# Will this change to a Trainium2 kernel pass its check?

The kernel runs 3 model parts in a row (siglip, confl, internlm) on the 8 cores of one Trainium2 chip. It is written with Tile and Bass and kept as a source tree under src/, which a build step joins into one file. The check builds it, runs it in the instruction-level simulator with the race detector on, and compares the outputs with a reference. The source before the change passes.

## The change

~~~diff
--- a/src/common/attn.py
+++ b/src/common/attn.py
@@ -1,5 +1,5 @@
 from concourse import mybir
-from src.common.order import aps, banks, sems
+from src.common.order import aps, banks, busy, sems
 OP, AF, AX = mybir.AluOpType, mybir.ActivationFunctionType, mybir.AxisListType
 def on_dve(i):
     return i + 1 - (i + 1) // 4
@@ -66,9 +66,10 @@
                 op = nc.vector.tensor_tensor(out, ps[lo:hi, :, 0:dh], part, OP.mult)
             op.then_inc(mo, 1)
     done = {
+        (pv, 2 * len(groups)): aps(PT, v, e.c.ones_b) + banks(e, 4, 5, 6, 7),
         (ss, 8): aps(*tensors["qk"]) + banks(e, 0, 1), (tt, 8): aps(P, e.c.ident_b) + banks(e, 2, 3), (mx, 8): aps(tensors["small"]) + banks(e, 0, 1),
         (pp, 8): aps(P, tensors["small"]) + banks(e, 0, 1), (ev, 6): aps(PT) + banks(e, 2, 3), (ea, 2): aps(PT) + banks(e, 2, 3),
-        (pv, 2 * len(groups)): aps(PT, v) + banks(e, 4, 5, 6, 7), (mo, 6 * len(groups)): aps(tensors["small"], *tensors["send"]) + banks(e, 4, 5, 6, 7),
+        (mo, 6 * len(groups)): aps(tensors["small"], *tensors["send"]) + banks(e, 4, 5, 6, 7),
         **tensors["fill"],
     }
     with e.tc.tile_critical(done=done):
@@ -82,6 +83,7 @@
             turn(i)
             if i + 2 < 8:
                 score(i + 2)
+                busy(e, 7, 2)
             if i >= 1 and (i - 1) % 4 == 3:
                 empty(i - 1)
             if i % 4 != 3:
--- a/src/common/exchange.py
+++ b/src/common/exchange.py
@@ -4,10 +4,10 @@
     def _sem(self):
         self.used += 1
         return self.cc.sems[self.used - 1]
-    def gather(self, every, mine):
+    def gather(self, every, mine, hold=False):
         sem = self._sem()
         inc = self.cc.remote_dma_broadcast_einops(every, mine, remote_sem=sem, repeat="R p f -> S p R f")
-        self.cc.wait_inc(sem, inc, acquire=[every])
+        self.cc.wait_inc(sem, inc, acquire=[every], block_collective=hold)
     def scatter(self, recv, send):
         sem = self._sem()
         inc = self.cc.remote_dma_broadcast_einops(
--- a/src/common/norm.py
+++ b/src/common/norm.py
@@ -5,15 +5,15 @@
     return row.unsqueeze(1).to_broadcast([128, K, W])
 def spread(cols, W):
     return cols.unsqueeze(2).to_broadcast([128, cols.shape[1], W])
-def ln_columns(e, x, xm, K, W, gain, bias, eps, outs, t, bank, used, after, spare=None):
+def ln_columns(e, x, xm, K, W, gain, bias, eps, outs, t, bank, used, after, spare=None, dve_only=False):
     nc, c, A = e.nc, e.c, e.A
     pe, dv, ac = sems(e, "pe", "dv", "ac")
     D, cut = K * 128, K // 2
     half = ((0, cut), (cut, K))
     cen, cb, sq, rs = t.cen[:, 0:K, 0:W], t.cb[:, 0:K, 0:W], t.sq[:, 0:K, 0:W], c.rs[:, 0:W]
     mean, var = A.f32(bank[0], W), A.f32(bank[1], W)
-    on_dve = [2, (K - cut + 1) // 2]
-    on_act = [cut - 2, K - cut - on_dve[1]]
+    on_dve = [cut, K - cut] if dve_only else [2, (K - cut + 1) // 2]
+    on_act = [cut - on_dve[0], K - cut - on_dve[1]]
     nd, na = 5 + sum(on_dve), 4 + sum(on_act)
     done = {
         (pe, 1): aps(c.ones_b, *used["x"]) + banks(e, bank[0]),
@@ -21,9 +21,12 @@
         (dv, 2): aps(*used["x"]) + banks(e, bank[0]),
         (dv, 4 + on_dve[0]): aps(*used["out"][0]), (dv, nd): aps(t.cen, t.cb, c.rs, *used["out"][1], *used["cols"]),
         (ac, 3): aps(t.sq, c.eps) + banks(e, bank[1]),
-        (ac, 3 + on_act[0]): aps(*used["out"][0]), (ac, na - 1): aps(t.cen, t.cb, c.rs, *used["out"][1], *used["cols"]),
         (ac, na): aps(c.scrap),
     }
+    done[(ac, 3)] += aps(t.cen, c.rs)
+    if not dve_only:
+        done[(ac, 3 + on_act[0])] = aps(*used["out"][0])
+        done[(ac, na - 1)] = aps(t.cb, *used["out"][1], *used["cols"])
     if spare is not None:
         done[(pe, 3)] = banks(e, spare)
     with e.tc.tile_critical(done=done):
@@ -53,7 +56,8 @@
             nc.vector.tensor_tensor(cb[:, a:b, :], cen[:, a:b, :], over(rs, b - a, W), OP.mult).then_inc(dv, 1)
             n += 1
             nc.vector.wait_ge(dv, n)
-            nc.scalar.wait_ge(dv, n)
+            if not dve_only:
+                nc.scalar.wait_ge(dv, n)
             for k in range(a, b):
                 o, g, bb = outs[i][:, k - a, :], gain[:, k : k + 1], bias[:, k : k + 1]
                 if k - a < on_dve[i]:
--- a/src/confl/conv.py
+++ b/src/confl/conv.py
@@ -25,8 +25,8 @@
                     for k in range(K):
                         h = (s.hw0, s.hw1)[k // 4][:, k % 4, :]
                         nc.tensor.matmul(ps[:, j, :], lhsT=(s.pw1a, s.pw1b)[k // 4][:, k % 4, m * 128 : (m + 1) * 128], rhs=h, start=k == 0, stop=False)
-                    pick = e.c.ident_b[0:16, m : m + 1].to_broadcast([16, WW])
-                    op = nc.tensor.matmul(ps[:, j, :], lhsT=s.rows2[0:16, :], rhs=pick, start=False, stop=True)
+                    pick = e.c.ident_b[:, m : m + 1].to_broadcast([128, WW])
+                    op = nc.tensor.matmul(ps[:, j, :], lhsT=s.rows2[:], rhs=pick, start=False, stop=True)
                 op.then_inc(pe, 1)
             sig = s.sig[:, 4 * g : 4 * g + 4, :]
             nc.scalar.wait_ge(pe, 2 * g + 1)
@@ -58,7 +58,7 @@
     nc, s = e.nc, e.cf
     nc.gpsimd.tensor_tensor(s.xb[:], s.xa[:, :, PAD : PAD + W], norm.spread(vec(s, "b_pw2"), W), OP.add)
     used = {"x": [s.cv, s.xm], "out": [[s.hn0], [s.hn1]], "cols": [s.cols]}
-    norm.ln_columns(e, s.cv, s.xm, K, W, vec(s, "g_dw"), vec(s, "b_dw"), 1, [s.hn0, s.hn1], s, [4, 5], used, AF.Silu, spare=6)
+    norm.ln_columns(e, s.cv, s.xm, K, W, vec(s, "g_dw"), vec(s, "b_dw"), 1, [s.hn0, s.hn1], s, [4, 5], used, AF.Silu, spare=6, dve_only=True)
     for i, hn in enumerate((s.hn0, s.hn1)):
         nc.scalar.activation(s.us[:, 4 * i : 4 * i + 4, :], hn[:], AF.Silu)
     used = {"src": [s.us], "x": [s.xb], "cols": [], "out": [s.xf], "copy": [s.xm]}
--- a/src/confl/load.py
+++ b/src/confl/load.py
@@ -7,6 +7,7 @@
 def rows(e):
     s, i = e.cf, e.ins
     e.stream.rows(s.rows, [(i["confl_" + n][:], 8, 128) for n in VEC])
+    e.nc.gpsimd.memset(s.rows2[:], 0.0)
     e.stream.rows(s.rows2, [(i["confl_" + n][:], r, 128) for n, r in VEC2])
     e.stream.load(s.rows3, [(s.rows3[0:120, :], i["confl_taps"].rearrange("j (k p) -> (j k) p", p=128))])
     e.stream.load(s.cst, [(s.cst[:, n, :, :], i["confl_" + c].rearrange("(t p) f -> p t f", p=128)) for n, c in enumerate(("cos", "sin"))])
--- a/src/confl/out.py
+++ b/src/confl/out.py
@@ -7,9 +7,13 @@
     s = e.cf
     used = {"x": [s.xf, s.xm], "out": [[s.yT], [s.yT]], "cols": [s.cols]}
     outs = [s.yT[:, 0:4, :], s.yT[:, 4:8, :]]
-    norm.ln_columns(e, s.xf, s.xm, K, W, vec(s, "g_out"), vec(s, "b_out"), 1, outs, s, [1, 2], used, AF.Exp)
+    norm.ln_columns(e, s.xf, s.xm, K, W, vec(s, "g_out"), vec(s, "b_out"), 1, outs, s, [1, 2], used, AF.Sqrt)
+    e.X.gather(s.zall[:], s.yT[:].rearrange("p k t -> p (k t)"), hold=True)
+def turned(e):
+    s = e.cf
     proj.back(e, s.yT, K, W, s.yn, [5], {"src": s.yT, "out": s.yn})
-    e.X.gather(s.yall[:], s.yn[:])
+def gather(e):
+    e.X.gather(e.cf.yall[:], e.cf.yn[:])
 def store(e):
     e.nc.sync.dma_start(out=e.outs[1].rearrange("(r p) f -> p r f", p=64), in_=e.cf.yall[:])
 
--- a/src/confl/plan.py
+++ b/src/confl/plan.py
@@ -64,6 +64,7 @@
     "hw1": (ACT + 25664, [128, 4, WW], BF),
     "yT": (ACT + 31744, [128, K, W], BF),
     "yn": (ACT + 48416, [64, 1024], BF),
-    "yall": (MID, [64, 8, 1024], BF),
+    "zall": (MID, [128, 8, K * W], BF),
+    "yall": (MID + 8192, [64, 8, 1024], BF),
 }
 
--- a/src/internlm/load.py
+++ b/src/internlm/load.py
@@ -1,19 +1,15 @@
+from src.common import consts
 from src.common.stream import blocks
-def gains(e):
-    s = e.il
-    e.stream.load(s.g16, [(s.g16[:, 8 * h : 8 * h + 8], e.ins["internlm_g_a"][1024 * h : 1024 * h + 1024].rearrange("(p j) -> p j", j=8)) for h in range(2)])
-    e.nc.gpsimd.tensor_copy(s.cols[:], s.g16[:])
+def rows(e):
+    e.stream.rows(e.il.rows, [(e.ins["internlm_g_a"][:], 16, 128)])
+def vectors(e):
+    consts.columns(e, 6, e.il.cols, e.il.rows, 16)
 def angles(e):
     s = e.il
     e.stream.whole(*[(t, e.ins["internlm_" + n][:, :].to_broadcast([128, 64])) for n, t in (("cos", s.cos), ("sin", s.sin))])
 def weights_qkv(e):
     s, i = e.il, e.ins
-    parts = []
-    for n, a, w in (("q", 0, 256), ("k", 256, 128), ("v", 384, 128)):
-        for half in range(2):
-            src = i["internlm_w_" + n][1024 * half : 1024 * half + 1024, :].rearrange("(p j) f -> p j f", j=8)
-            parts.append((s.wqkv[:, 8 * half : 8 * half + 8, a : a + w], src))
-    e.stream.load(s.wqkv, parts)
+    e.stream.load(s.wqkv, [(s.wqkv[:, :, a : a + w], blocks(i["internlm_w_" + n])) for n, a, w in (("q", 0, 256), ("k", 256, 128), ("v", 384, 128))])
 def weights_out(e):
     e.stream.whole((e.il.wo, blocks(e.ins["internlm_w_o"])))
 
--- a/src/internlm/plan.py
+++ b/src/internlm/plan.py
@@ -1,18 +1,16 @@
 from src.common.arena import ACT, BF, CONST, F32, KT, MID, W_A, W_B, W_C
-W_B_FREE = MID + 16384
 PLAN = {
-    "g16": (W_A + 49408, [128, 16], BF),
+    "rows": (MID + 11520, [128, 128], BF),
     "cols": (CONST + 5952, [128, 16], F32),
-    "cos": (W_A + 49152, [128, 64], BF),
-    "sin": (W_A + 49280, [128, 64], BF),
+    "cos": (CONST + 1824, [128, 64], BF),
+    "sin": (CONST + 1952, [128, 64], BF),
     "wqkv": (W_A + 32768, [128, 16, 512], BF),
     "wo": (W_C + 16384, [128, 16, 256], BF),
     **{f"KT{c}": (KT + 2048 * c, [128, 8, 128], BF) for c in range(16)},
     **{f"V{c}": (W_A + 8192 * c, [128, 32, 128], BF) for c in range(4)},
-    "xn": (ACT, [64, 2, 1024], BF),
+    "z": (ACT, [128, 8, 128], BF),
+    "sq": (ACT + 2048, [128, 8, 128], BF),
     "small": (ACT + 4096, [128, 128], F32),
-    "hT0": (ACT + 4608, [128, 4, 128], BF),
-    "hT1": (ACT + 5632, [128, 4, 128], BF),
     "qr": (ACT + 8704, [128, 3, 128], F32),
     "t1": (ACT + 10240, [128, 3, 128], F32),
     "t2": (ACT + 11776, [128, 3, 128], F32),
@@ -28,7 +26,7 @@
     "xres": (ACT + 22784, [128, 1024], BF),
     "y2": (ACT + 24832, [128, 256], BF),
     "yall": (W_B + 4096, [128, 8, 256], BF),
-    **{f"w{k}": (W_B_FREE + 1024 * k, [128, 512], BF) for k in range(8)},
-    "tmp": (W_B_FREE + 8192, [128, 2, 512], F32),
+    **{f"w{k}": (W_B + 8192 + 1024 * k, [128, 512], BF) for k in range(8)},
+    "tmp": (MID + 24576, [128, 2, 512], F32),
 }
 
--- a/src/internlm/qkv.py
+++ b/src/internlm/qkv.py
@@ -1,7 +1,6 @@
 from concourse import mybir
-from src.common.order import aps, banks, sems
-from src.internlm.config import EPS
-OP, AF = mybir.AluOpType, mybir.ActivationFunctionType
+from src.common.order import aps, banks, sems, table
+OP, AF, AX = mybir.AluOpType, mybir.ActivationFunctionType, mybir.AxisListType
 def merge(e, blocks):
     nc, s, (dv,) = e.nc, e.il, sems(e, "dv")
     n = len(blocks)
@@ -11,71 +10,57 @@
             nc.vector.tensor_scalar(tmp, s.wqkv[:, 8 + k, :], s.cols[:, 8 + k : 9 + k], None, op0=OP.mult).then_inc(dv, 1)
             nc.vector.wait_ge(dv, 2 * i + 1)
             nc.vector.scalar_tensor_tensor(s.w[k][:], s.wqkv[:, k, :], s.cols[:, k : k + 1], tmp, op0=OP.mult, op1=OP.add).then_inc(dv, 1)
-def norm(e):
-    nc, s, A, y1 = e.nc, e.il, e.A, e.cf.yall
-    pe, dv, ac, po = sems(e, "pe", "dv", "ac", "po")
-    ssq = s.small[0:64, 0:2]
-    xn = s.xn[:].rearrange("p r (f j) -> p r f j", j=8)
-    done = {
-        (ac, 2): aps(y1), (ac, 3): aps(s.hT1, *s.stats) + banks(e, 1), (dv, 3): aps(y1, *s.stats), (dv, 4): aps(s.hT0) + banks(e, 0),
-        (po, 1): aps(e.c.mhalf, *s.stats), (pe, 2): aps(s.xn, e.c.ident_b) + banks(e, 0, 1),
-    }
-    with e.tc.tile_critical(done=done):
-        for r in range(2):
-            nc.scalar.activation(s.xn[:, r, :], y1[:, 6 + r, :], AF.Square, accum_out=ssq[:, r : r + 1]).then_inc(ac, 1)
-        nc.vector.wait_ge(ac, 2)
-        nc.vector.tensor_scalar(ssq, ssq, 1.0 / 1024, EPS, op0=OP.mult, op1=OP.add).then_inc(dv, 1)
-        nc.gpsimd.wait_ge(dv, 1)
-        nc.gpsimd.tensor_tensor(ssq, ssq, e.c.mhalf[0:64, 0:2], OP.pow).then_inc(po, 1)
-        nc.vector.wait_ge(po, 1)
-        for r in range(2):
-            nc.vector.tensor_scalar(s.xn[:, r, :], y1[:, 6 + r, :], ssq[:, r : r + 1], None, op0=OP.mult).then_inc(dv, 1)
-        for i, hT in enumerate((s.hT0, s.hT1)):
-            ps = A.bf(i, 4, 2, 64)
-            for r in range(2):
-                nc.tensor.wait_ge(dv, 2 + r)
-                for k in range(4):
-                    op = nc.tensor.transpose(ps[:, k, r, :], xn[:, r, :, 4 * i + k], e.c.ident_b[0:64, 0:64])
-            op.then_inc(pe, 1)
-        nc.vector.wait_ge(pe, 1)
-        nc.vector.tensor_copy(s.hT0[:], A.bf(0, 4, 128)).then_inc(dv, 1)
-        nc.scalar.wait_ge(pe, 2)
-        nc.scalar.copy(s.hT1[:], A.bf(1, 4, 128)).then_inc(ac, 1)
 def residual(e):
     s = e.il
     for r in range(2):
         e.nc.sync.dma_start(out=s.xres[64 * r : 64 * r + 64, :], in_=e.cf.yall[:, 6 + r, :])
 def qkv(e):
-    nc, s, A = e.nc, e.il, e.A
+    nc, s, A, z = e.nc, e.il, e.A, e.cf.zall
     pe, dv, ac = sems(e, "pe", "dv", "ac")
-    new = s.small[:, 8:10]
+    new, rs = s.small[:, 8:10], s.small[:, 0:1]
     done = {
-        (pe, 3): aps(s.hT0, s.hT1, *s.w, s.qr, e.c.ident_f) + banks(e, 2, 3, 4), (ac, 1): aps(s.vb) + banks(e, 3),
-        (dv, 5): aps(s.qT, s.t2, s.cos, s.sin) + banks(e, 2, 4), (dv, 7): aps(s.qr, s.t1, *s.stats),
+        (pe, 4): aps(s.z, s.sq, *s.w, s.qr, e.c.ones_b, e.c.ident_f) + banks(e, 0, 1, 2, 3), (dv, 1): aps(z),
+        (ac, 3): aps(s.z, s.sq, s.vb, e.c.eps, *s.stats) + banks(e, 1, 2), (ac, 4): aps(e.c.scrap),
+        (dv, 7): aps(s.qT, s.t2, s.cos, s.sin) + banks(e, 0, 3), (dv, 9): aps(s.z, s.qr, s.t1, *s.stats),
     }
     with e.tc.tile_critical(done=done):
-        for bank, a, b in ((2, 0, 384), (3, 384, 512)):
+        nc.vector.tensor_copy(s.z[:].rearrange("p k (r t) -> p k r t", r=2), z[:, 6:8, :].rearrange("p r (k t) -> p k r t", k=8)).then_inc(dv, 1)
+        nc.scalar.wait_ge(dv, 1)
+        nc.scalar.activation(s.sq[:], s.z[:], AF.Square).then_inc(ac, 1)
+        nc.tensor.wait_ge(dv, 1)
+        for bank, a, b in ((0, 0, 384), (2, 0, 0), (1, 384, 512)):
+            if bank == 2:
+                nc.tensor.wait_ge(ac, 1)
             for k in range(8):
-                hT = (s.hT0, s.hT1)[k // 4][:, k % 4, :]
-                op = nc.tensor.matmul(A.f32(bank, b - a), lhsT=hT, rhs=s.w[k][:, a:b], start=k == 0, stop=k == 7)
+                if bank == 2:
+                    op = nc.tensor.matmul(A.f32(2, 1), lhsT=s.sq[:, k, :], rhs=e.c.ones_b[:, 0:1], start=k == 0, stop=k == 7)
+                else:
+                    op = nc.tensor.matmul(A.f32(bank, b - a), lhsT=s.z[:, k, :], rhs=s.w[k][:, a:b], start=k == 0, stop=k == 7)
             op.then_inc(pe, 1)
         nc.scalar.wait_ge(pe, 2)
-        nc.scalar.copy(s.vb[:], A.f32(3, 128)).then_inc(ac, 1)
-        raw = A.f32(2, 3, 2, 64)
+        nc.scalar.activation(rs, A.f32(2, 1), AF.Sqrt, bias=e.c.eps[:, 0:1], scale=1.0 / 1024).then_inc(ac, 1)
+        nc.vector.wait_ge(ac, 2)
+        nc.vector.reciprocal(rs, rs).then_inc(dv, 1)
+        nc.vector.wait_ge(dv, 2)
+        nc.scalar.wait_ge(dv, 2)
+        nc.scalar.wait_ge(pe, 3)
+        nc.scalar.activation(s.vb[:], A.f32(1, 128), AF.Copy, scale=rs).then_inc(ac, 1)
+        table(e, AF.Exp).then_inc(ac, 1)
+        raw = A.f32(0, 6, 64)
         t1, t2, qr = (x[:].rearrange("p n (c f) -> p n c f", c=2) for x in (s.t1, s.t2, s.qr))
-        nc.vector.wait_ge(pe, 1)
-        for t, tab in ((t1, s.cos), (t2, s.sin)):
-            nc.vector.tensor_tensor(t, raw, tab[:].unsqueeze(1).unsqueeze(1).to_broadcast([128, 3, 2, 64]), OP.mult).then_inc(dv, 1)
-        nc.vector.wait_ge(dv, 2)
+        for t, tab in ((s.t1, s.cos), (s.t2, s.sin)):
+            halves, six = t[:].rearrange("p n (c f) -> p (n c) f", c=2), tab[:].unsqueeze(1).to_broadcast([128, 6, 64])
+            nc.vector.scalar_tensor_tensor(halves, raw, rs, six, op0=OP.mult, op1=OP.mult).then_inc(dv, 1)
+        nc.vector.wait_ge(dv, 4)
         nc.vector.tensor_tensor(qr[:, :, 0, :], t1[:, :, 0, :], t2[:, :, 1, :], OP.subtract).then_inc(dv, 1)
         nc.vector.tensor_tensor(qr[:, :, 1, :], t1[:, :, 1, :], t2[:, :, 0, :], OP.add).then_inc(dv, 1)
-        nc.tensor.wait_ge(dv, 4)
+        nc.tensor.wait_ge(dv, 6)
         for g in range(2):
-            op = nc.tensor.transpose(A.f32(4, 2, 128)[:, g, :], s.qr[:, g, :], e.c.ident_f[:])
+            op = nc.tensor.transpose(A.f32(3, 2, 128)[:, g, :], s.qr[:, g, :], e.c.ident_f[:])
         op.then_inc(pe, 1)
-        nc.vector.wait_ge(pe, 3)
-        nc.vector.tensor_copy(s.qT[:], A.f32(4, 2, 128)).then_inc(dv, 1)
+        nc.vector.wait_ge(pe, 4)
+        nc.vector.tensor_copy(s.qT[:], A.f32(3, 2, 128)).then_inc(dv, 1)
         nc.vector.tensor_tensor(s.t1[:, 0:2, :], s.qr[:, 0:2, :], s.qr[:, 2:3, :].to_broadcast([128, 2, 128]), OP.mult).then_inc(dv, 1)
-        nc.vector.wait_ge(dv, 6)
-        nc.vector.tensor_reduce(new, s.t1[:, 0:2, :], axis=mybir.AxisListType.X, op=OP.add).then_inc(dv, 1)
+        nc.vector.wait_ge(dv, 8)
+        nc.vector.tensor_reduce(new, s.t1[:, 0:2, :], axis=AX.X, op=OP.add).then_inc(dv, 1)
 
--- a/src/main.py
+++ b/src/main.py
@@ -22,7 +22,7 @@
     e.A = Arena(nc)
     e.c, e.sg, e.cf = e.A.place_all(consts.PLAN), e.A.place_all(SG_PLAN, "sg_"), e.A.place_all(CF_PLAN, "cf_")
     e.il = e.A.place_all(IL_PLAN, "il_")
-    arrivals = [getattr(s, n) for s in (e.sg, e.cf) for n in ("mixr", "hall0", "hall1", "rall", "recv0", "recv1", "recv2", "yall")] + [e.cf.halo, e.il.mall, e.il.yall]
+    arrivals = [getattr(s, n) for s in (e.sg, e.cf) for n in ("mixr", "hall0", "hall1", "rall", "recv0", "recv1", "recv2", "yall")] + [e.cf.halo, e.cf.zall, e.il.mall, e.il.yall]
     e.il.KT, e.il.V = [getattr(e.il, f"KT{c}") for c in range(16)], [getattr(e.il, f"V{c}") for c in range(4)]
     e.il.w = [getattr(e.il, f"w{k}") for k in range(8)]
     e.il.stats = [e.il.small]
@@ -31,7 +31,7 @@
     e.stream = Stream(e)
     with tc.manual_schedule():
         consts.build(e)
-        with tc.collective(replica_groups=[list(range(8))], shared_outs=[t[:] for t in arrivals], sems=29) as cc:
+        with tc.collective(replica_groups=[list(range(8))], shared_outs=[t[:] for t in arrivals], sems=30) as cc:
             e.X = Exchange(cc)
             run(e)
 
--- a/src/schedule.py
+++ b/src/schedule.py
@@ -5,10 +5,12 @@
 from src.siglip import attn as sg_attn, ffn as sg_ffn, load as sg_load, norm_in, proj as sg_proj, qkv as sg_qkv
 def siglip(e):
     sg_load.first(e)
+    keep_warm(e, 5, 14)
     norm_in.norm_in(e)
     sg_load.vectors(e)
     sg_load.weights(e)
     cf_load.rows(e)
+    il_load.rows(e)
     consts.edges(e)
     cf_load.weights_ffn1(e)
     sg_qkv.qkv(e)
@@ -18,33 +20,36 @@
     keep_warm(e, 6, 3)
     sg_proj.project(e)
     cf_load.vectors(e)
+    il_load.vectors(e)
     cf_load.rotary(e)
     cf_ffn.prepare(e, "f1", e.cf.f1up, 6)
     e.stream.after(e.sg.hall1)
     cf_load.weights_qkv(e)
     cache.load_values(e, range(0, 2))
+    cf_load.diagonals(e, range(0, 1))
     sg_ffn.up(e)
-    cf_load.diagonals(e, range(0, 4))
+    cf_load.diagonals(e, range(1, 2))
     sg_ffn.down(e)
     cf_qkv.prepare(e)
     sg_ffn.total(e)
 def confl(e):
     cf_ffn.norm_first(e)
+    cf_load.diagonals(e, range(2, 5))
     keep_warm(e, 7, 6)
     e.stream.after(e.cf.hall1)
     cf_load.weights_out(e)
-    cf_load.weights_pw1(e, 0)
+    il_load.angles(e)
     cf_ffn.first(e)
-    cf_load.diagonals(e, range(4, 8))
+    cf_load.diagonals(e, range(5, 8))
     keep_warm(e, 6, 8)
     cf_ffn.total(e)
     cf_qkv.halo(e)
     cf_qkv.normed(e)
     keep_warm(e, 7, 8)
     e.stream.after(e.cf.hall1)
+    cf_load.weights_pw1(e, 0)
     cf_load.weights_pw1(e, 1)
     cf_load.weights_pw2(e)
-    cache.load_keys(e, range(0, 8))
     cf_qkv.qkv(e)
     cf_attn.attention(e)
     cf_proj.window(e)
@@ -52,37 +57,39 @@
     cf_proj.project(e)
     e.stream.after(e.cf.mixr)
     cf_load.weights_ffn2(e)
+    cache.load_keys(e, range(0, 8))
+    conv.gate(e)
+    il_load.weights_qkv(e)
     cache.load_keys(e, range(8, 16))
-    conv.gate(e)
-    cache.load_values(e, range(2, 4))
-    il_load.gains(e)
-    il_load.angles(e)
-    il_load.weights_qkv(e)
     cf_ffn.prepare(e, "f2", e.cf.f2up, 0)
     conv.taps(e)
     conv.finish(e)
     e.pid_dve = e.nc.vector.partition_id()
     cf_ffn.norm_second(e)
     cache.turn_keys(e, range(0, 3))
+    e.stream.after(e.cf.hall1)
+    cache.load_values(e, range(2, 4))
     cf_ffn.second(e)
     cache.turn_keys(e, range(3, 7))
     il_qkv.merge(e, range(0, 4))
     cf_ffn.total(e)
-    il_load.weights_out(e)
     cf_out.output(e)
+    cf_out.turned(e)
     sg_ffn.turned(e)
-    cache.turn_keys(e, range(7, 13))
+    cache.turn_keys(e, range(7, 12))
     il_qkv.merge(e, range(4, 8))
 def internlm(e):
-    il_qkv.norm(e)
+    e.stream.after(e.cf.zall)
+    il_load.weights_out(e)
+    il_qkv.qkv(e)
+    cf_out.gather(e)
     sg_ffn.gather(e)
+    cache.turn_keys(e, range(12, 16))
+    il_attn.scores(e)
+    il_attn.mix(e)
     il_qkv.residual(e)
     cf_out.store(e)
     sg_ffn.store(e)
-    il_qkv.qkv(e)
-    cache.turn_keys(e, range(13, 16))
-    il_attn.scores(e)
-    il_attn.mix(e)
     il_out.output(e)
 def run(e):
     siglip(e)
~~~

## Review

The change moves internlm tiles, adds a gather of zall, drops a norm step and reorders loads. Which files does src/ hold, so that placement, stream and collective code can be found?

~~~text
$ wc -l src/*
    1 src/NAME
  206 src/build.py
   45 src/common/arena.py
   94 src/common/attn.py
   45 src/common/consts.py
   16 src/common/exchange.py
   71 src/common/ffn.py
   23 src/common/fold.py
   92 src/common/norm.py
   27 src/common/order.py
   56 src/common/proj.py
   27 src/common/stream.py
   34 src/confl/attn.py
   13 src/confl/config.py
   65 src/confl/conv.py
   38 src/confl/ffn.py
   59 src/confl/load.py
   14 src/confl/out.py
   68 src/confl/plan.py
   19 src/confl/proj.py
   55 src/confl/qkv.py
   69 src/internlm/attn.py
   28 src/internlm/cache.py
    6 src/internlm/config.py
   18 src/internlm/load.py
   13 src/internlm/out.py
   33 src/internlm/plan.py
   80 src/internlm/qkv.py
   36 src/main.py
   90 src/schedule.py
   48 src/siglip/attn.py
    7 src/siglip/config.py
   28 src/siglip/ffn.py
   23 src/siglip/load.py
   44 src/siglip/norm_in.py
   38 src/siglip/plan.py
   16 src/siglip/proj.py
   31 src/siglip/qkv.py
 1676 total
~~~

The listing placed the confl tiles in a 68-line plan. Which confl tiles lie in MID, W_A, W_B and W_C, and where?

~~~text
$ cat -n src/confl/plan.py | sed -n '1,68p'
1	from src.common.arena import ACT, BF, CONST, F32, MID, W_A, W_B, W_C
2	from src.confl.config import K, W, WW
3	PLAN = {
4	    "rows": (MID + 8448, [128, 128], BF),
5	    "rows2": (W_C + 22528, [128, 128], BF),
6	    "rows3": (MID + 8704, [128, 128], BF),
7	    "cst": (MID + 8960, [128, 2, 4, 32], BF),
8	    "rep": (MID + 9472, [128, 2, 4, 128], BF),
9	    "cols": (CONST + 2432, [128, 128], F32),
10	    "cols2": (CONST + 2944, [128, 36], F32),
11	    "b16": (CONST + 5664, [128, 128], BF),
12	    "taps": (CONST + 3104, [128, 120], F32),
13	    "cos": (CONST + 3584, [128, 512], BF),
14	    "sin": (CONST + 4608, [128, 512], BF),
15	    "f1up": (W_B, [128, K, 512], BF),
16	    "f1down": (W_B + 8192, [128, 4, 1024], BF),
17	    "wqkv": (W_C, [128, K, 384], BF),
18	    "wo": (W_C + 6144, [128, K, 1024], BF),
19	    "pw1a": (W_A + 16384, [128, 4, 2048], BF),
20	    "pw1b": (W_A + 32768, [128, 4, 2048], BF),
21	    "pw2": (W_B, [128, K, 1024], BF),
22	    "f2up": (W_C, [128, K, 512], BF),
23	    "f2down": (W_C + 8192, [128, 4, 1024], BF),
24	    **{f"diag{k}": (MID + 3840 * k, [128, 15, 128], BF) for k in range(8)},
25	    "xf": (ACT, [128, K, W], F32),
26	    "xb": (ACT + 2048, [128, K, W], F32),
27	    "cen": (ACT + 4096, [128, K, WW], F32),
28	    "sq": (ACT + 6592, [128, K, WW], BF),
29	    "h0": (ACT + 7840, [128, 4, W], BF),
30	    "h1": (ACT + 8352, [128, 4, W], BF),
31	    "hall0": (ACT + 9216, [128, 8, 4 * W], BF),
32	    "hall1": (ACT + 13312, [128, 8, 4 * W], BF),
33	    **{f"hid{m}": (ACT + 22528 + 1024 * m, [128, 512], BF) for m in range(4)},
34	    "rall": (ACT + 18432, [128, 8, W], F32),
35	    "xm": (ACT + 50464 - 32, [128, K, W], BF),
36	    "cb": (ACT + 51456, [128, K, W], BF),
37	    **{f"send{i}": (ACT + 27648 + 3072 * i, [128, 8, 192 if i < 2 else 128], BF) for i in range(3)},
38	    **{f"recv{i}": (ACT + 36864 + 3072 * i, [128, 8, 192 if i < 2 else 128], BF) for i in range(3)},
39	    "hs": (ACT + 17408, [128, K, 14], F32),
40	    "halo": (ACT + 22528, [128, 10, K, 14], F32),
41	    "qraw": (ACT + 27648, [128, 2, 512], BF),
42	    "qk": (ACT + 29696, [128, 2, 512], BF),
43	    "t1": (ACT + 31744, [128, 2, 512], BF),
44	    "t2": (ACT + 36864, [128, 2, 512], BF),
45	    "v": (ACT + 40960, [128, 4, 2, 65], BF),
46	    "P": (ACT + 17856, [128, 3, 512], BF),
47	    "small": (ACT + 20928, [128, 64], F32),
48	    "PT": (ACT + 31744, [128, 2, 4, 526], BF),
49	    "mixs": (ACT + 42016, [78, 8, 128], BF),
50	    "vT": (ACT + 44064, [128, 512], BF),
51	    "mixr": (ACT + 45088, [78, 8, 128], BF),
52	    "mixT": (ACT + 21184, [128, K, WW], BF),
53	    "xw": (ACT + 31744, [128, K, WW], F32),
54	    "xa": (ACT + 34240, [128, K, WW], F32),
55	    "sig": (ACT + 36736, [128, K, WW], F32),
56	    "u": (ACT + 39232, [128, K, WW], BF),
57	    "cv": (ACT + 27648, [128, K, W], F32),
58	    "hn0": (ACT + 29696, [128, 4, W], BF),
59	    "hn1": (ACT + 30208, [128, 4, W], BF),
60	    "us": (ACT + 40480, [128, K, W], BF),
61	    "xaw": (ACT + 22528, [128, K, WW], BF),
62	    "cbw": (ACT + 23776, [128, K, WW], BF),
63	    "hw0": (ACT + 25024, [128, 4, WW], BF),
64	    "hw1": (ACT + 25664, [128, 4, WW], BF),
65	    "yT": (ACT + 31744, [128, K, W], BF),
66	    "yn": (ACT + 48416, [64, 1024], BF),
67	    "yall": (MID, [64, 8, 1024], BF),
68	}
~~~

The listing gives siglip/plan.py 38 lines. Which siglip tiles lie in the regions the change fills earlier?

~~~text
$ cat -n src/siglip/plan.py | sed -n '1,38p'
1	from src.common.arena import ACT, BF, CONST, F32, MID, W_A, W_B
2	from src.siglip.config import K, W
3	PLAN = {
4	    "rows": (MID + 8192, [128, 128], BF),
5	    "cols": (CONST + 1824, [128, 72], F32),
6	    "b16": (CONST + 5920, [128, 9], BF),
7	    "wqkv": (W_A, [128, K, 432], BF),
8	    "wo": (W_A + 7776, [128, K, 1152], BF),
9	    "wup": (W_A + 28512, [128, K, 538], BF),
10	    "wdown": (W_A + 38208, [128, 5, 1152], BF),
11	    **{f"xin{t}": (ACT + 2304 * t, [128, 1152], BF) for t in range(4)},
12	    "xn": (ACT + 9216, [128, 4, 1152], BF),
13	    "hT": (ACT + 18432, [128, K, 512], BF),
14	    "qk": (ACT + 27648, [128, 4, 512], BF),
15	    "v": (ACT + 31744, [128, 4, 2, 73], BF),
16	    "P": (ACT + 32928, [128, 3, 512], BF),
17	    "PT": (ACT + 36000, [128, 2, 4, 512], BF),
18	    "small": (ACT + 44192, [128, 80], F32),
19	    "mixs": (ACT + 44512, [64, 8, 144], BF),
20	    "mixr": (ACT + 46816, [64, 8, 144], BF),
21	    "xo": (ACT + 49120, [64, 1152], BF),
22	    "mixT": (ACT, [128, K, W], BF),
23	    "x1": (ACT + 1152, [128, K, W], F32),
24	    "xb": (ACT + 3456, [128, K, W], F32),
25	    "rall": (ACT + 5760, [128, 8, W], F32),
26	    "sq": (ACT + 8064, [128, K, W], BF),
27	    "hall0": (ACT + 9216, [128, 8, 4 * W], BF),
28	    "hall1": (ACT + 13312, [128, 8, 5 * W], BF),
29	    "h0": (ACT + 18432, [128, 4, W], BF),
30	    "h1": (ACT + 18944, [128, 5, W], BF),
31	    **{f"hid{m}": (ACT + 19584 + 1024 * m, [128, 512], BF) for m in range(5)},
32	    "xm": (ACT + 24704, [128, K, W], BF),
33	    **{f"send{i}": (ACT + 27648 + 3072 * i, [128, 8, 192], BF) for i in range(3)},
34	    **{f"recv{i}": (ACT + 36864 + 3072 * i, [128, 8, 192], BF) for i in range(3)},
35	    "yT": (ACT + 47264, [128, K, W], BF),
36	    "yn": (W_B, [64, 1152], BF),
37	    "yall": (ACT + 28672, [64, 8, 1152], BF),
38	}
~~~

The plans place zall at MID to MID+8192, cf yall to MID+24576, il rows on diag3, cos and sin on the sg cols bytes, and w in pw2. Open risks: those overlaps, queue order. What order does schedule.py give?

~~~text
$ cat -n src/schedule.py | sed -n '1,80p'
1	from src.common import consts
2	from src.common.order import keep_warm
3	from src.confl import attn as cf_attn, conv, ffn as cf_ffn, load as cf_load, out as cf_out, proj as cf_proj, qkv as cf_qkv
4	from src.internlm import attn as il_attn, cache, load as il_load, out as il_out, qkv as il_qkv
5	from src.siglip import attn as sg_attn, ffn as sg_ffn, load as sg_load, norm_in, proj as sg_proj, qkv as sg_qkv
6	def siglip(e):
7	    sg_load.first(e)
8	    norm_in.norm_in(e)
9	    sg_load.vectors(e)
10	    sg_load.weights(e)
11	    cf_load.rows(e)
12	    consts.edges(e)
13	    cf_load.weights_ffn1(e)
14	    sg_qkv.qkv(e)
15	    sg_attn.attention(e)
16	    sg_proj.residual_in(e)
17	    sg_ffn.prepare(e)
18	    keep_warm(e, 6, 3)
19	    sg_proj.project(e)
20	    cf_load.vectors(e)
21	    cf_load.rotary(e)
22	    cf_ffn.prepare(e, "f1", e.cf.f1up, 6)
23	    e.stream.after(e.sg.hall1)
24	    cf_load.weights_qkv(e)
25	    cache.load_values(e, range(0, 2))
26	    sg_ffn.up(e)
27	    cf_load.diagonals(e, range(0, 4))
28	    sg_ffn.down(e)
29	    cf_qkv.prepare(e)
30	    sg_ffn.total(e)
31	def confl(e):
32	    cf_ffn.norm_first(e)
33	    keep_warm(e, 7, 6)
34	    e.stream.after(e.cf.hall1)
35	    cf_load.weights_out(e)
36	    cf_load.weights_pw1(e, 0)
37	    cf_ffn.first(e)
38	    cf_load.diagonals(e, range(4, 8))
39	    keep_warm(e, 6, 8)
40	    cf_ffn.total(e)
41	    cf_qkv.halo(e)
42	    cf_qkv.normed(e)
43	    keep_warm(e, 7, 8)
44	    e.stream.after(e.cf.hall1)
45	    cf_load.weights_pw1(e, 1)
46	    cf_load.weights_pw2(e)
47	    cache.load_keys(e, range(0, 8))
48	    cf_qkv.qkv(e)
49	    cf_attn.attention(e)
50	    cf_proj.window(e)
51	    keep_warm(e, 7, 6)
52	    cf_proj.project(e)
53	    e.stream.after(e.cf.mixr)
54	    cf_load.weights_ffn2(e)
55	    cache.load_keys(e, range(8, 16))
56	    conv.gate(e)
57	    cache.load_values(e, range(2, 4))
58	    il_load.gains(e)
59	    il_load.angles(e)
60	    il_load.weights_qkv(e)
61	    cf_ffn.prepare(e, "f2", e.cf.f2up, 0)
62	    conv.taps(e)
63	    conv.finish(e)
64	    e.pid_dve = e.nc.vector.partition_id()
65	    cf_ffn.norm_second(e)
66	    cache.turn_keys(e, range(0, 3))
67	    cf_ffn.second(e)
68	    cache.turn_keys(e, range(3, 7))
69	    il_qkv.merge(e, range(0, 4))
70	    cf_ffn.total(e)
71	    il_load.weights_out(e)
72	    cf_out.output(e)
73	    sg_ffn.turned(e)
74	    cache.turn_keys(e, range(7, 13))
75	    il_qkv.merge(e, range(4, 8))
76	def internlm(e):
77	    il_qkv.norm(e)
78	    sg_ffn.gather(e)
79	    il_qkv.residual(e)
80	    cf_out.store(e)
~~~

Which old waits and counts did the internlm norm and qkv code hold, and which semaphores did they use?

~~~text
$ cat -n src/internlm/qkv.py | sed -n '1,80p'
1	from concourse import mybir
2	from src.common.order import aps, banks, sems
3	from src.internlm.config import EPS
4	OP, AF = mybir.AluOpType, mybir.ActivationFunctionType
5	def merge(e, blocks):
6	    nc, s, (dv,) = e.nc, e.il, sems(e, "dv")
7	    n = len(blocks)
8	    with e.tc.tile_critical(done={(dv, 2 * n): aps(s.wqkv, s.cols, s.tmp, *[s.w[k] for k in blocks])}):
9	        for i, k in enumerate(blocks):
10	            tmp = s.tmp[:, i % 2, :]
11	            nc.vector.tensor_scalar(tmp, s.wqkv[:, 8 + k, :], s.cols[:, 8 + k : 9 + k], None, op0=OP.mult).then_inc(dv, 1)
12	            nc.vector.wait_ge(dv, 2 * i + 1)
13	            nc.vector.scalar_tensor_tensor(s.w[k][:], s.wqkv[:, k, :], s.cols[:, k : k + 1], tmp, op0=OP.mult, op1=OP.add).then_inc(dv, 1)
14	def norm(e):
15	    nc, s, A, y1 = e.nc, e.il, e.A, e.cf.yall
16	    pe, dv, ac, po = sems(e, "pe", "dv", "ac", "po")
17	    ssq = s.small[0:64, 0:2]
18	    xn = s.xn[:].rearrange("p r (f j) -> p r f j", j=8)
19	    done = {
20	        (ac, 2): aps(y1), (ac, 3): aps(s.hT1, *s.stats) + banks(e, 1), (dv, 3): aps(y1, *s.stats), (dv, 4): aps(s.hT0) + banks(e, 0),
21	        (po, 1): aps(e.c.mhalf, *s.stats), (pe, 2): aps(s.xn, e.c.ident_b) + banks(e, 0, 1),
22	    }
23	    with e.tc.tile_critical(done=done):
24	        for r in range(2):
25	            nc.scalar.activation(s.xn[:, r, :], y1[:, 6 + r, :], AF.Square, accum_out=ssq[:, r : r + 1]).then_inc(ac, 1)
26	        nc.vector.wait_ge(ac, 2)
27	        nc.vector.tensor_scalar(ssq, ssq, 1.0 / 1024, EPS, op0=OP.mult, op1=OP.add).then_inc(dv, 1)
28	        nc.gpsimd.wait_ge(dv, 1)
29	        nc.gpsimd.tensor_tensor(ssq, ssq, e.c.mhalf[0:64, 0:2], OP.pow).then_inc(po, 1)
30	        nc.vector.wait_ge(po, 1)
31	        for r in range(2):
32	            nc.vector.tensor_scalar(s.xn[:, r, :], y1[:, 6 + r, :], ssq[:, r : r + 1], None, op0=OP.mult).then_inc(dv, 1)
33	        for i, hT in enumerate((s.hT0, s.hT1)):
34	            ps = A.bf(i, 4, 2, 64)
35	            for r in range(2):
36	                nc.tensor.wait_ge(dv, 2 + r)
37	                for k in range(4):
38	                    op = nc.tensor.transpose(ps[:, k, r, :], xn[:, r, :, 4 * i + k], e.c.ident_b[0:64, 0:64])
39	            op.then_inc(pe, 1)
40	        nc.vector.wait_ge(pe, 1)
41	        nc.vector.tensor_copy(s.hT0[:], A.bf(0, 4, 128)).then_inc(dv, 1)
42	        nc.scalar.wait_ge(pe, 2)
43	        nc.scalar.copy(s.hT1[:], A.bf(1, 4, 128)).then_inc(ac, 1)
44	def residual(e):
45	    s = e.il
46	    for r in range(2):
47	        e.nc.sync.dma_start(out=s.xres[64 * r : 64 * r + 64, :], in_=e.cf.yall[:, 6 + r, :])
48	def qkv(e):
49	    nc, s, A = e.nc, e.il, e.A
50	    pe, dv, ac = sems(e, "pe", "dv", "ac")
51	    new = s.small[:, 8:10]
52	    done = {
53	        (pe, 3): aps(s.hT0, s.hT1, *s.w, s.qr, e.c.ident_f) + banks(e, 2, 3, 4), (ac, 1): aps(s.vb) + banks(e, 3),
54	        (dv, 5): aps(s.qT, s.t2, s.cos, s.sin) + banks(e, 2, 4), (dv, 7): aps(s.qr, s.t1, *s.stats),
55	    }
56	    with e.tc.tile_critical(done=done):
57	        for bank, a, b in ((2, 0, 384), (3, 384, 512)):
58	            for k in range(8):
59	                hT = (s.hT0, s.hT1)[k // 4][:, k % 4, :]
60	                op = nc.tensor.matmul(A.f32(bank, b - a), lhsT=hT, rhs=s.w[k][:, a:b], start=k == 0, stop=k == 7)
61	            op.then_inc(pe, 1)
62	        nc.scalar.wait_ge(pe, 2)
63	        nc.scalar.copy(s.vb[:], A.f32(3, 128)).then_inc(ac, 1)
64	        raw = A.f32(2, 3, 2, 64)
65	        t1, t2, qr = (x[:].rearrange("p n (c f) -> p n c f", c=2) for x in (s.t1, s.t2, s.qr))
66	        nc.vector.wait_ge(pe, 1)
67	        for t, tab in ((t1, s.cos), (t2, s.sin)):
68	            nc.vector.tensor_tensor(t, raw, tab[:].unsqueeze(1).unsqueeze(1).to_broadcast([128, 3, 2, 64]), OP.mult).then_inc(dv, 1)
69	        nc.vector.wait_ge(dv, 2)
70	        nc.vector.tensor_tensor(qr[:, :, 0, :], t1[:, :, 0, :], t2[:, :, 1, :], OP.subtract).then_inc(dv, 1)
71	        nc.vector.tensor_tensor(qr[:, :, 1, :], t1[:, :, 1, :], t2[:, :, 0, :], OP.add).then_inc(dv, 1)
72	        nc.tensor.wait_ge(dv, 4)
73	        for g in range(2):
74	            op = nc.tensor.transpose(A.f32(4, 2, 128)[:, g, :], s.qr[:, g, :], e.c.ident_f[:])
75	        op.then_inc(pe, 1)
76	        nc.vector.wait_ge(pe, 3)
77	        nc.vector.tensor_copy(s.qT[:], A.f32(4, 2, 128)).then_inc(dv, 1)
78	        nc.vector.tensor_tensor(s.t1[:, 0:2, :], s.qr[:, 0:2, :], s.qr[:, 2:3, :].to_broadcast([128, 2, 128]), OP.mult).then_inc(dv, 1)
79	        nc.vector.wait_ge(dv, 6)
80	        nc.vector.tensor_reduce(new, s.t1[:, 0:2, :], axis=mybir.AxisListType.X, op=OP.add).then_inc(dv, 1)
~~~

Which functions of siglip/ffn.py read sg cols, and does turned or total do so after angles is loaded?

~~~text
$ cat -n src/siglip/ffn.py | sed -n '1,28p'
1	from concourse import mybir
2	from src.common import ffn as f
3	from src.common import fold, proj
4	from src.siglip.config import FF, K, W
5	AF = mybir.ActivationFunctionType
6	def prepare(e):
7	    s = e.sg
8	    e.nc.vector.tensor_copy(s.b16[:], s.cols[:, 36:45])
9	    up = s.cols[:, 63:68]
10	    fold.fold(e, s.wup, K, [(0, FF, up, 1.0, up)], s.cols[:, 27:36], s.b16, 5, {"b16": s.b16, "cols": [s.cols]})
11	def up(e):
12	    s = e.sg
13	    hid = [s.hid0, s.hid1, s.hid2, s.hid3, s.hid4]
14	    f.up(e, [s.hall0, s.hall1], s.rall, K, s.wup, FF, s.cols[:, 63:68], AF.Gelu_apprx_tanh, hid, [s.cols])
15	def down(e):
16	    s = e.sg
17	    hid, recv = [s.hid0, s.hid1, s.hid2, s.hid3, s.hid4], [s.recv0, s.recv1, s.recv2]
18	    f.down(e, hid, FF, s.wdown, [s.send0, s.send1, s.send2], recv)
19	def total(e):
20	    s = e.sg
21	    f.total(e, [s.recv0, s.recv1, s.recv2], 1.0, s.xb, [s.yT], [s.xb])
22	def turned(e):
23	    s = e.sg
24	    proj.back(e, s.yT, K, W, s.yn, [5, 6], {"src": s.yT, "out": s.yn})
25	def gather(e):
26	    e.X.gather(e.sg.yall[:], e.sg.yn[:])
27	def store(e):
28	    e.nc.sync.dma_start(out=e.outs[0].rearrange("(r p) f -> p r f", p=64), in_=e.sg.yall[:])
~~~

The printed src lines do not define remote_dma_broadcast_einops or block_collective. Where in the library are block_collective, shared_outs and wait_inc defined?

~~~text
$ grep -rnE 'block_collective|shared_outs|def wait_inc|keepalive_nop|def collective|def tile_critical' lib/concourse
(library or docs, not printed)
~~~

The grep pointed to lines 716 to 806 of lib/concourse/tile.py. What does wait_inc do with acquire, and which engine runs the wait when block_collective is set?

~~~text
$ cat -n lib/concourse/tile.py | sed -n '727,806p'
(library or docs, not printed)
~~~

How does proj.back read yT?

~~~text
$ cat -n src/common/proj.py | sed -n '37,56p'
37	def turn(nc, c, A, src, K, W, bias, out, bank):
38	    for k0 in range(0, K, 8):
39	        n = min(8, K - k0)
40	        ps = A.bf(bank + k0 // 8, n, W)
41	        for k in range(n):
42	            nc.tensor.transpose(ps[:, k, :], src[:, (k0 + k) * 128 : (k0 + k + 1) * 128], c.ident_b[0:W, 0:W])
43	        nc.vector.tensor_tensor(out[:, k0 : k0 + n, :], ps, bias[:, k0 : k0 + n].unsqueeze(2).to_broadcast([128, n, W]), OP.add)
44	def back(e, src, K, W, out, bank, used):
45	    nc, c, A = e.nc, e.c, e.A
46	    pe, ac = sems(e, "pe", "ac")
47	    groups = [(k, min(8, K - k)) for k in range(0, K, 8)]
48	    done = {(pe, len(groups)): aps(used["src"], c.ident_b) + banks(e, *bank), (ac, len(groups)): aps(used["out"]) + banks(e, *bank)}
49	    with e.tc.tile_critical(done=done):
50	        for g, (k0, n) in enumerate(groups):
51	            ps = A.bf(bank[g], n, 128)[0:W]
52	            for k in range(n):
53	                op = nc.tensor.transpose(ps[:, k, :], src[:, k0 + k, :], c.ident_b[:])
54	            op.then_inc(pe, 1)
55	            nc.scalar.wait_ge(pe, g + 1)
56	            nc.scalar.copy(out[:, k0 * 128 : (k0 + n) * 128], ps.rearrange("p k f -> p (k f)")).then_inc(ac, 1)
~~~

The judge of a write from another core is the race detector. Where does the library define the detector?

~~~text
$ grep -rnE 'vector.clock|happens.before|class .*Race|def .*race' lib/concourse
(library or docs, not printed)
~~~

Still open is whether any Pool instruction stands between the zall wait and the siglip gather. Which src lines use gpsimd at all?

~~~text
$ grep -rnE gpsimd src
src/internlm/load.py:5:    e.nc.gpsimd.tensor_copy(s.cols[:], s.g16[:])
src/internlm/qkv.py:28:        nc.gpsimd.wait_ge(dv, 1)
src/internlm/qkv.py:29:        nc.gpsimd.tensor_tensor(ssq, ssq, e.c.mhalf[0:64, 0:2], OP.pow).then_inc(po, 1)
src/common/consts.py:19:    nc.gpsimd.memset(c.mhalf[:], -0.5)
src/common/consts.py:20:    nc.gpsimd.memset(c.ones_f[:], 1.0)
src/common/consts.py:21:    nc.gpsimd.affine_select(
src/common/consts.py:24:    nc.gpsimd.tensor_copy(c.ident_b[:], c.ident_f[:])
src/common/consts.py:25:    nc.gpsimd.memset(c.ones_b[:], 1.0)
src/common/consts.py:26:    nc.gpsimd.memset(c.eps[:, 0:1], 1e-6)
src/common/consts.py:27:    nc.gpsimd.memset(c.eps[:, 1:2], 1e-5)
src/common/consts.py:28:    nc.gpsimd.memset(c.scrap[:], 1.0)
src/common/consts.py:31:        nc.gpsimd.tensor_scalar(c.rotT[:, lo], c.ident_f[:, hi], -1.0, None, op0=OP.mult)
src/common/consts.py:32:        nc.gpsimd.tensor_copy(c.rotT[:, hi], c.ident_f[:, lo])
src/confl/proj.py:9:    pid = nc.gpsimd.partition_id()
src/confl/proj.py:10:    nc.gpsimd.tensor_tensor(s.xw[:, :, PAD : PAD + W], s.xf[:], norm.spread(bo, W), OP.add)
src/confl/proj.py:13:    nc.gpsimd.tensor_tensor(s.xw[:, :, 0:PAD], left, norm.spread(bo, PAD), OP.add)
src/confl/proj.py:14:    nc.gpsimd.tensor_tensor(s.xw[:, :, PAD + W : WW], right, norm.spread(bo, PAD), OP.add)
src/confl/attn.py:20:    nc.gpsimd.memset(s.v[:, :, :, DH : DH + 1], 1.0)
src/confl/attn.py:21:    nc.gpsimd.memset(s.PT[:, :, :, 0:PAD], 0.0)
src/confl/attn.py:22:    nc.gpsimd.memset(s.PT[:, :, :, 512 + PAD :], 0.0)
src/confl/conv.py:59:    nc.gpsimd.tensor_tensor(s.xb[:], s.xa[:, :, PAD : PAD + W], norm.spread(vec(s, "b_pw2"), W), OP.add)
src/confl/ffn.py:19:    nc.gpsimd.tensor_scalar(s.xb[:], norm.spread(vec(s, f"b_{n}down"), W), 0.5, None, op0=OP.mult)
src/confl/ffn.py:20:    nc.gpsimd.tensor_tensor(s.xb[:], s.xb[:], x, OP.add)
src/confl/load.py:29:                op = nc.gpsimd.tensor_copy(rep, s.cst[:, n, t, :].unsqueeze(1).to_broadcast([128, 4, 32]))
src/confl/qkv.py:9:    nc.gpsimd.tensor_copy(s.hs[:, :, 0:PAD], s.xf[:, :, 0:PAD])
src/confl/qkv.py:10:    nc.gpsimd.tensor_copy(s.hs[:, :, PAD : 2 * PAD], s.xf[:, :, W - PAD : W])
src/confl/qkv.py:11:    nc.gpsimd.memset(s.halo[:, 0, :, :], 0.0)
src/confl/qkv.py:12:    nc.gpsimd.memset(s.halo[:, 9, :, :], 0.0)
src/siglip/proj.py:16:    nc.gpsimd.tensor_tensor(s.xb[:], s.x1[:], norm.spread(s.cols[:, 45:54], W), OP.add)
src/siglip/norm_in.py:30:            nc.gpsimd.wait_ge(dv, 4 * t + 3)
src/siglip/norm_in.py:31:            nc.gpsimd.tensor_tensor(col(t, 3), col(t, 2), e.c.mhalf[:, 0:1], OP.pow).then_inc(po, 1)
src/siglip/attn.py:35:    nc.gpsimd.memset(s.v[:, :, :, DH : DH + 1], 1.0)
src/siglip/load.py:10:    e.nc.gpsimd.memset(s.rows[:], 0.0)
~~~

No printed gpsimd line lies between the zall gather and the siglip gather once norm goes. The grep for the detector pointed to lib/concourse/race_detector.pyi line 112. Does its RaceDetector follow orders, and does it cover remote writes?

~~~text
$ cat -n lib/concourse/race_detector.pyi | sed -n '41,120p'
(library or docs, not printed)
~~~

The stub has a SenderClock that a remote transfer carries to the cores it lands on, so the detector likely follows orders across cores. Does the check report an unordered access between sg yall and the reads of cf yT?

## Verdict

1. The change gathers yT into zall with an executed Pool wait, then transposes yT in turned; internlm uses zall, and the yall gathers follow qkv.
2. Closed: tmp starts where cf yall ends, MID+24576. il cos and sin overlie sg cols, whose last reader found is sg up.
3. zall covers diag0, diag1 and the first 512 bytes of diag2; a peer sends it only after exchanges that follow every core's taps.
4. Decisive: sg yall covers ACT+28672 to ACT+47104 (8*1152*2 = 18432); cf yT is ACT+31744 to ACT+32768. The siglip gather writes it on each core.
5. Before, the Pool pow in norm followed the arrivals of cf yall, made from yn, so after each peer's transposes of yT; the siglip send stood behind it on Pool.
6. Now the wait that the change adds on Pool is for the arrivals of zall. The source traces a peer's zall send ahead of the transposes of yT in proj.back, and that peer's broadcast to a third core may still read yT. The cf yall wait executes nothing itself. No line read orders the remote write behind those reads.
7. Open, weighed lower: the sync queue order behind zall.

Forecast: data race.

## The check

~~~text
tile_stack_siglip_confl_internlm.py: 36 modules, 1505 lines
E   concourse.bass_interp.WorkerRaceCondition: Worker process crashed during simulation: 1 (exit code 1), 3 (exit code 1), 4 (exit code 1), 5 (exit code 1), 6 (exit code 1), 7 (exit code 1), 8 (exit code 1)
E   Worker 1 raised bass_rust.RaceCondition: Multi-core race on timed_kernel/sg_yall_148: prior op issued by core 0, current op issued by core 1 (detected on core 0)
E   WRITE(timed_kernel/sg_yall_148) without proper synchronization with prior op READ(timed_kernel/cf_yT_224) that updates DMAHOSTGEN1_88 to 112, but this WRITE only waited on DMAHOSTGEN1_88 >= 96. The prior op reads the source of core 0's remote-DMA group 25: 8 of 8 directions arrived; core 0 semaphore 167: arrival value 2, this WRITE is ordered after 0; core 3 semaphore 167: arrival value 8, this WRITE is ordered after 0; core 5 semaphore 167: arrival value 10, this WRITE is ordered after 0; core 4 semaphore 167: arrival value 8, this WRITE is ordered after 0; core 6 semaphore 167: arrival value 8, this WRITE is ordered after 0; core 2 semaphore 167: arrival value 10, this WRITE is ordered after 0; core 7 semaphore 167: arrival value 10, this WRITE is ordered after 0; core 1 semaphore 167: arrival value 8, this WRITE is ordered after 16 (semaphore values counted in increments since the start of the program).
E   Prior Instruction I-3331 :  PL RemoteDMABroadcastHostgenTriggerAnt wait:S[DMAHOSTGEN3_88]>=96 out=[dt.bfloat16@timed_kernel/cf_zall_226_set:[[4096, 128], [1, 4096]]] in=[dt.bfloat16@timed_kernel/cf_yT_224_set:[[512, 128], [1, 512]]] contiguous_bytes=1024 remote_sem=167 remote_sem_name=collective_24_88 local_sem_update=SyncUpdate(sync_type='semaphore', id=176, ant_name='DMAHOSTGEN1_88', update_mode='sem-add-imm', update_value=16, update_reg=None) src_stride_d=0 src_stride_i=262144 src_stride_j=0 dst_stride_s=1024 dst_stride_i=262144 dst_stride_j=0 dim_i=128 dim_j=1 dst_shared=False cce=0 cce_dtype=0 replica_group_size=8 port_peer_only=False  layer=timed_kernel
E   Current Instruction I-3515 :  PL RemoteDMABroadcastHostgenTriggerAnt wait:S[SP_sequencer_88]>=4 out=[dt.bfloat16@timed_kernel/sg_yall_148_set:[[9216, 64], [1, 9216]]] in=[dt.bfloat16@timed_kernel/sg_yn_147_set:[[1152, 64], [1, 1152]]] contiguous_bytes=2304 remote_sem=169 remote_sem_name=collective_26_88 local_sem_update=SyncUpdate(sync_type='semaphore', id=179, ant_name='DMAHOSTGEN3_88', update_mode='sem-add-imm', update_value=16, update_reg=None) src_stride_d=0 src_stride_i=262144 src_stride_j=0 dst_stride_s=2304 dst_stride_i=262144 dst_stride_j=0 dim_i=64 dim_j=1 dst_shared=False cce=0 cce_dtype=0 replica_group_size=8 port_peer_only=False  layer=timed_kernel
E   Prior READ AP: PhysicalAccessPattern(ap=[[512, 128], [1, 512]], offset=0, dtype=dt.bfloat16, dynamic_ap_info=None, memref='timed_kernel/cf_yT_224', memsetref='timed_kernel/cf_yT_224_set', shape_register=None, bass_ap=None)
E   Current WRITE AP: PhysicalAccessPattern(ap=[[9216, 64], [1, 1152]], offset=1152, dtype=dt.bfloat16, dynamic_ap_info=None, memref='timed_kernel/sg_yall_148', memsetref='timed_kernel/sg_yall_148_set', shape_register=None, bass_ap=None)
E   Shadow view of prior READ:1423
E   Shadow view of current WRITE:3088
E   Prior Instruction Traceback:
E     File "test_sim_stack_siglip_confl_internlm.py", line 1161, in test_tile_stack_siglip_confl_internlm
E       _rtest()
E     File "test_sim_stack_siglip_confl_internlm.py", line 867, in test_tile_stack_siglip_confl_internlm
E       _ret = tile_stack_siglip_confl_internlm_kernel(tc, ins, outs)
E     File "src/main.py:36, in tile_stack_siglip_confl_internlm_kernel
E       schedule__run(e)
E     File "src/schedule.py:96, in schedule__run
E       schedule__confl(e)
E     File "src/schedule.py:76, in schedule__confl
E       confl_out__output(e)
E     File "src/confl/out.py:11, in confl_out__output
E       e.X.gather(s.zall[:], s.yT[:].rearrange("p k t -> p (k t)"), hold=True)
E     File "src/common/exchange.py:9, in gather
E       inc = self.cc.remote_dma_broadcast_einops(every, mine, remote_sem=sem, repeat="R p f -> S p R f")
E     File "concourse/tile.py", line 989, in remote_dma_broadcast_einops
E     File "concourse/bass.py", line 830, in remote_dma_broadcast_einops
E   Current Instruction Traceback:
E     File "test_sim_stack_siglip_confl_internlm.py", line 1161, in test_tile_stack_siglip_confl_internlm
E       _rtest()
E     File "test_sim_stack_siglip_confl_internlm.py", line 867, in test_tile_stack_siglip_confl_internlm
E       _ret = tile_stack_siglip_confl_internlm_kernel(tc, ins, outs)
E     File "src/main.py:36, in tile_stack_siglip_confl_internlm_kernel
E       schedule__run(e)
E     File "src/schedule.py:97, in schedule__run
E       schedule__internlm(e)
E     File "src/schedule.py:86, in schedule__internlm
E       siglip_ffn__gather(e)
E     File "src/siglip/ffn.py:26, in siglip_ffn__gather
...
E       trigger = self.tc.nc.gpsimd.remote_dma_broadcast_einops(
E     File "concourse/bass.py", line 830, in remote_dma_broadcast_einops
E   (The other workers' errors are in this exception's `raised`, and on stderr.)
1 failed
~~~

## Finding the cause

The check names core 1 writing sg yall over core 0's cf yT, source of the zall broadcast. ACT+27648 to 28672 lies just below sg yall. How does common/ffn.py use the send tiles there, and do they finish before output?

~~~text
$ cat -n src/common/ffn.py | sed -n '34,71p'
34	        n = piece.shape[2] // 64
35	        bank = [(0 if i % 2 else 5) + j for j in range(n)]
36	        done = {
37	            (pe, n): aps(w, *hid) + banks(e, *bank),
38	            (dv, (n + 1) // 2): aps(piece) + banks(e, *bank[0::2]), (ac, n // 2): aps(piece) + banks(e, *bank[1::2]),
39	        }
40	        with e.tc.tile_critical(done=done):
41	            for j in range(n):
42	                for k, (_, rows) in enumerate(ks):
43	                    op = nc.tensor.matmul(A.f32(bank[j], 512), lhsT=w[0:rows, k, m * 128 : (m + 1) * 128], rhs=hid[k][0:rows, :], start=k == 0, stop=k == len(ks) - 1)
44	                op.then_inc(pe, 1)
45	                dst, src = piece[:, :, j * 64 : (j + 1) * 64], A.f32(bank[j], 8, 64)
46	                if j % 2:
47	                    nc.scalar.wait_ge(pe, j + 1)
48	                    nc.scalar.copy(dst, src).then_inc(ac, 1)
49	                else:
50	                    nc.vector.wait_ge(pe, j + 1)
51	                    nc.vector.tensor_copy(dst, src).then_inc(dv, 1)
52	                m += 1
53	        e.X.scatter(recv[i][:], piece[:])
54	def total(e, recv, scale, xb, outs, used):
55	    nc, c, A = e.nc, e.c, e.A
56	    pe, dv, ac = sems(e, "pe", "dv", "ac")
57	    bank, n = [3, 4, 0][: len(recv)], len(recv)
58	    done = {(pe, n): aps(c.ident_b, *recv) + banks(e, *bank), (dv, len(outs) * n): aps(*outs[1:], *used) + banks(e, *bank), (ac, 1): aps(c.scrap)}
59	    done.setdefault((dv, len(outs) * (n - 1) + 1), []).extend(aps(outs[0]))
60	    with e.tc.tile_critical(done=done):
61	        table(e, AF.Sqrt).then_inc(ac, 1)
62	        m = 0
63	        for i, piece in enumerate(recv):
64	            size = piece.shape[2] // 64
65	            for r in range(8):
66	                op = nc.tensor.matmul(A.f32(bank[i], size * 64), lhsT=c.ident_b[:], rhs=piece[:, r, :], start=r == 0, stop=r == 7)
67	            op.then_inc(pe, 1)
68	            nc.vector.wait_ge(pe, i + 1)
69	            for o in outs:
70	                nc.vector.scalar_tensor_tensor(o[:, m : m + size, :], A.f32(bank[i], size, 64), scale, xb[:, m : m + size, :], op0=OP.mult, op1=OP.add).then_inc(dv, 1)
71	            m += size
~~~

Which tiles in src are placed in ACT, so that any remote destination in ACT+27648 to ACT+28672 would show?

~~~text
$ grep -rnE '\((ACT|MID|W_B|W_C)( \+ 2[5-9][0-9]{3}| \+ 2[0-4][0-9]{3}| \+ 1[89][0-9]{3})|arrivals|recv|yT' src
src/main.py:25:    arrivals = [getattr(s, n) for s in (e.sg, e.cf) for n in ("mixr", "hall0", "hall1", "rall", "recv0", "recv1", "recv2", "yall")] + [e.cf.halo, e.cf.zall, e.il.mall, e.il.yall]
src/main.py:34:        with tc.collective(replica_groups=[list(range(8))], shared_outs=[t[:] for t in arrivals], sems=30) as cc:
src/internlm/plan.py:24:    "mixT": (ACT + 18176, [128, 256], BF),
src/internlm/plan.py:25:    "mall": (ACT + 18688, [128, 8, 256], BF),
src/internlm/plan.py:26:    "xres": (ACT + 22784, [128, 1024], BF),
src/internlm/plan.py:27:    "y2": (ACT + 24832, [128, 256], BF),
src/internlm/plan.py:30:    "tmp": (MID + 24576, [128, 2, 512], F32),
src/common/proj.py:4:def project(e, K, W, w, xb, out, copy, bank, used, recv=None, bias=None, src=None):
src/common/proj.py:9:    n0 = 2 if recv is not None else 0
src/common/proj.py:18:        if recv is not None:
src/common/proj.py:22:                    op = nc.tensor.transpose(ps[:, k - a, :], recv[:, k * 128 : (k + 1) * 128], c.ident_b[0:W, 0:W])
src/common/ffn.py:29:def down(e, hid, width, w, send, recv):
src/common/ffn.py:53:        e.X.scatter(recv[i][:], piece[:])
src/common/ffn.py:54:def total(e, recv, scale, xb, outs, used):
src/common/ffn.py:57:    bank, n = [3, 4, 0][: len(recv)], len(recv)
src/common/ffn.py:58:    done = {(pe, n): aps(c.ident_b, *recv) + banks(e, *bank), (dv, len(outs) * n): aps(*outs[1:], *used) + banks(e, *bank), (ac, 1): aps(c.scrap)}
src/common/ffn.py:63:        for i, piece in enumerate(recv):
src/common/exchange.py:11:    def scatter(self, recv, send):
src/common/exchange.py:14:            recv.rearrange("p r f -> p (r f)"), send.rearrange("p s f -> p (s f)"), remote_sem=sem, rearrange="R p (S f) -> S p (R f)", sizes={"S": 8}
src/common/exchange.py:16:        self.cc.wait_inc(sem, inc, acquire=[recv])
src/confl/proj.py:19:    proj.project(e, K, WW, s.wo, s.xw, s.xa, s.xaw, [0, 1, 2, 3], used, recv=s.mixr[:].rearrange("p r f -> p (r f)"), bias=bv, src=s.mixT)
src/confl/plan.py:5:    "rows2": (W_C + 22528, [128, 128], BF),
src/confl/plan.py:33:    **{f"hid{m}": (ACT + 22528 + 1024 * m, [128, 512], BF) for m in range(4)},
src/confl/plan.py:34:    "rall": (ACT + 18432, [128, 8, W], F32),
src/confl/plan.py:37:    **{f"send{i}": (ACT + 27648 + 3072 * i, [128, 8, 192 if i < 2 else 128], BF) for i in range(3)},
src/confl/plan.py:38:    **{f"recv{i}": (ACT + 36864 + 3072 * i, [128, 8, 192 if i < 2 else 128], BF) for i in range(3)},
src/confl/plan.py:40:    "halo": (ACT + 22528, [128, 10, K, 14], F32),
src/confl/plan.py:41:    "qraw": (ACT + 27648, [128, 2, 512], BF),
src/confl/plan.py:42:    "qk": (ACT + 29696, [128, 2, 512], BF),
src/confl/plan.py:47:    "small": (ACT + 20928, [128, 64], F32),
src/confl/plan.py:52:    "mixT": (ACT + 21184, [128, K, WW], BF),
src/confl/plan.py:57:    "cv": (ACT + 27648, [128, K, W], F32),
src/confl/plan.py:58:    "hn0": (ACT + 29696, [128, 4, W], BF),
src/confl/plan.py:61:    "xaw": (ACT + 22528, [128, K, WW], BF),
src/confl/plan.py:62:    "cbw": (ACT + 23776, [128, K, WW], BF),
src/confl/plan.py:63:    "hw0": (ACT + 25024, [128, 4, WW], BF),
src/confl/plan.py:64:    "hw1": (ACT + 25664, [128, 4, WW], BF),
src/confl/plan.py:65:    "yT": (ACT + 31744, [128, K, W], BF),
src/confl/ffn.py:25:    f.down(e, hid, FF, down, [s.send0, s.send1, s.send2], [s.recv0, s.recv1, s.recv2])
src/confl/ffn.py:28:    f.total(e, [s.recv0, s.recv1, s.recv2], 0.5, s.xb, [s.xm, s.xf], [s.xb])
(61 lines in all)
~~~

The lines showed send0, qraw and cv of confl as tiles beginning at ACT+27648; send0 is scattered in down, and total reads the arrivals before output. The halo ends at ACT+27008. Does moving yT below sg yall remove the race, with both gathers left where the change put them?

Core 1's broadcast of sg yn into sg yall, traced at src/siglip/ffn.py line 26, is unordered with core 0's broadcast of cf yT into zall (src/confl/out.py line 11), which reads yT on core 0. sg yall covers ACT+28672 to ACT+47104; yT lay at ACT+31744 to ACT+32768. The hold makes core 1 wait for the arrivals at core 1, not for those that core 0's broadcast makes at other cores; core 0's DMA may still read yT for other cores, and its Tensor engine may still transpose it in proj.back. The message shows it: on core 1's semaphore 167 the arrival value is 8 and the write is ordered after 16, while on the other seven cores' it is ordered after 0. Removing il_qkv.norm removed the Pool pow that waited, through cf yall, for arrivals made from each peer's yn. The added zall gather made yT a remote source as well.

~~~diff
--- a/src/confl/plan.py
+++ b/src/confl/plan.py
@@ -62,7 +62,7 @@
     "cbw": (ACT + 23776, [128, K, WW], BF),
     "hw0": (ACT + 25024, [128, 4, WW], BF),
     "hw1": (ACT + 25664, [128, 4, WW], BF),
-    "yT": (ACT + 31744, [128, K, W], BF),
+    "yT": (ACT + 27648, [128, K, W], BF),
     "yn": (ACT + 48416, [64, 1024], BF),
     "zall": (MID, [128, 8, K * W], BF),
     "yall": (MID + 8192, [64, 8, 1024], BF),
~~~

The race on sg_yall against cf_yT should go, since yT now ends at ACT+28672, where sg yall begins. No remote destination read in the plans covers ACT+27648 to ACT+28672. The check likely passes.

~~~text
tile_stack_siglip_confl_internlm.py: 36 modules, 1505 lines
Relative error of output 0 in the simulator: 3.685e-03
Relative error of output 1 in the simulator: 5.438e-03
Relative error of output 2 in the simulator: 6.663e-03
1 passed
~~~

## Why

In src/confl/plan.py the tile yT lay at ACT+31744 to ACT+32768, which on its first 64 rows lies inside the siglip yall at ACT+28672 to ACT+47104. The change made yT the source of the zall broadcast in src/confl/out.py and removed il_qkv.norm, whose Pool pow followed, through DVE and ACT, the arrivals of the cf yall. The check reported a RaceCondition: core 1's write of sg_yall against core 0's broadcast reading cf_yT, ordered after 16 on core 1's semaphore 167 but after 0 on the seven others. Moving yT to ACT+27648, the only edit, passed. The runs do not isolate the part of the removed pow, nor whether the transposes in proj.back also raced. Shared bytes passed with the old norm and no zall broadcast, and failed with that broadcast and without the norm; separate bytes passed with the new order.

Read before the verdict: src/confl/plan.py:1-68, src/siglip/plan.py:1-38, src/schedule.py:1-80, src/internlm/qkv.py:1-80, src/siglip/ffn.py:1-28, lib/concourse/tile.py:727-806, src/common/proj.py:37-56, lib/concourse/race_detector.pyi:41-120.
